# Will this change to a Trainium2 kernel pass its check?

The kernel runs 3 model parts in a row (gptneo, yuan, nllbd) on the 8 cores of one Trainium2 chip. It is written with Tile and Bass and kept as a source tree under src/, which a build step joins into one file. The check builds it, runs it in the instruction-level simulator with the race detector on, and compares the outputs with a reference. The source before the change passes.

## The change

~~~diff
--- a/src/common/layout.py
+++ b/src/common/layout.py
@@ -15,10 +15,10 @@
     **{f"w_{n}": (128 * K + 8 * K * i, 8 * K, "load", "qkv") for i, n in enumerate("qkv")},
     "y0_t": (112 * K, 4 * K, "qkv", "qkv"),
     "sq_junk": (116 * K, 4 * K, "qkv", "qkv"),
-    "qk_s": (116 * K, 2 * K, "rope", "rope"),
-    "qk_cos": (118 * K, 2 * K, "rope", "rope"),
-    "qk_sin": (120 * K, 2 * K, "rope", "rope"),
-    "qk_rot": (122 * K, 2 * K, "rope", "rope"),
+    "qk_s": (136 * K, 2 * K, "rope", "keys2"),
+    "qk_cos": (138 * K, 2 * K, "rope", "keys2"),
+    "qk_sin": (140 * K, 2 * K, "rope", "keys2"),
+    "qk_rot": (142 * K, 2 * K, "rope", "keys2"),
     **{f"k_raw{i}": (152 * K + 8 * K * i, 8 * K, "load", "keys0") for i in range(3)},
     **{f"k_raw{i}": (56 * K - 8 * K * (i - 3), 8 * K, "keys0", "keys1") for i in (3, 4)},
     **{f"k_raw{i}": (152 * K + 8 * K * (i - 5), 8 * K, "sum0", "keys2") for i in (5, 6, 7)},
@@ -38,7 +38,7 @@
     "w_up3": (96 * K, 8 * K, "part", "mlp"),
     "w_down3": (104 * K, 8 * K, "part", "mlp"),
     **{f"w_att3_{i}": (136 * K + 2 * K * i, 2 * K, "values", "cross") for i in range(6)},
-    "mem": (112 * K, 6 * K, "sum1", "memory"),
+    "mem": (112 * K, 6 * K, "values", "memory"),
     "mem_t": (118 * K, 6 * K, "memory", "ln2"),
     "kc_t": (124 * K, 768, "cross", "cross"),
     "vc": (124 * K + 768, 768, "cross", "crossmix"),
@@ -62,10 +62,10 @@
     "y1_blk0": (204 * K, 256, "sum1", "sum1"),
     "y1_blk1": (204 * K + 256, 256, "sum1", "crossmix"),
     "v_new": (206 * K + 512, 1 * K, "qkv", "probs"),
-    "q_bf": (124 * K, 512, "rope", "rope"),
+    "q_bf": (144 * K, 512, "rope", "keys2"),
     "q_t": (204 * K + 512, 512, "qkv", "keys2"),
     "pv_new": (122 * K, 512, "probs", "values"),
-    "dot_junk": (124 * K + 512, 512, "rope", "rope"),
+    "dot_junk": (144 * K + 512, 512, "rope", "keys2"),
     "stat": (205 * K, 256, "load", "final"),
     "rx_gptneo_parts": (176 * K, 4 * K, "load", "final"),
     "rx_gptneo_y": (180 * K, 4 * K, "load", "final"),
@@ -109,8 +109,8 @@
     "y0": (0, 1, "sum0", "sum0"),
     "h_t0": (0, 1, "qkv", "qkv"),
     "h_t1": (1, 1, "qkv", "qkv"),
-    "qk": (2, 1, "qkv", "qkv"),
-    "v": (3, 1, "qkv", "qkv"),
+    "qk": (2, 1, "qkv", "rope"),
+    "v": (3, 1, "qkv", "keys2"),
     "q_t": (0, 1, "rope", "rope"),
     "s_t": (0, 1, "keys2", "probs"),
     "s": (1, 1, "probs", "probs"),
--- a/src/nllbd/weights.py
+++ b/src/nllbd/weights.py
@@ -19,15 +19,15 @@
     env.stream.group(k.rows3, [(k.rows3[:, i, :], row(n)) for i, n in enumerate(("b_o", "b_co", "b_down"))], sync)
 def first(env):
     env.w_att = [env.sbuf(f"w_att3_{i}", [P, KT, P]) for i in range(len(ATT))]
+    env.mem = env.sbuf("mem", [P, RT, D])
     _attention(env, "w_q", "w_k", "w_v")
+    env.stream.load(env.mem, env.ins["nllbd_mem"][:, :].rearrange("(r p) d -> p r d", p=P))
 def second(env, arrived):
     env.stream.hold(arrived)
-    env.mem = env.sbuf("mem", [P, RT, D])
-    env.stream.load(env.mem, env.ins["nllbd_mem"][:, :].rearrange("(r p) d -> p r d", p=P))
     env.w_o3 = _full(env, "w_o", "w_o3")
-    _attention(env, "w_ck", "w_cv", "w_cq")
 def third(env, arrived):
     env.stream.hold(arrived)
+    _attention(env, "w_ck", "w_cv", "w_cq")
     env.w_co3 = _full(env, "w_co", "w_co3")
     env.w_up3 = env.sbuf("w_up3", [P, KT, HID])
     env.stream.load(env.w_up3, _rows(env, "w_up"))
--- a/src/schedule.py
+++ b/src/schedule.py
@@ -35,14 +35,17 @@
             vals.load(c)
         warm(env, k, "warm_qkv", 12)
         q = qkv.project(env, k, y0)
+        qkv.scale(env, k, q)
         cache.turn(5)
         qkv.turn(env, k, q)
+        for c in (6, 7):
+            cache.turn(c)
+        qkv.operand(env, k, q)
         outproj.own_columns(env, y0)
         probs.prepare(env, k)
         outproj.loads(env)
         for c in (6, 7):
             vals.load(c)
-            cache.turn(c)
         env.stream.store(env.outs[0][:, :], y0[:].rearrange("p r f -> p (r f)"))
         s_t = scores.begin(env)
         for c in range(8):
@@ -55,14 +58,14 @@
         mix = vals.run(p)
         sent0 = outproj.partial(env, xch, mix, 0)
         part1 = outproj.partial_sums(env, mix, 1)
-        warm(env, k, "warm_part", 12)
+        warm(env, k, "warm_part", 11)
         y1 = outproj.total(env, k, xch, sent0, 0)
         sent1 = outproj.send(xch, part1, 1)
         nllbd_weights.second(env, y1)
-        warm(env, k, "warm_ln1", 22)
+        warm(env, k, "warm_ln1", 26)
         res, heads = selfattn.run(env, k, xch, y1)
         mem = memory.turn(env, k)
-        warm(env, k, "warm_mix", 6)
+        warm(env, k, "warm_mix", 7)
         nllbd_weights.third(env, heads)
         selfattn.finish(env, k, res, heads)
         memory.keys_values(env, k, mem)
--- a/src/yuan/qkv.py
+++ b/src/yuan/qkv.py
@@ -26,41 +26,41 @@
     out = Query()
     out.qk, out.v_acc, out.rstd, out.rstd_q = qk, v, rstd, rstd_q
     return out
+def scale(env, k, out):
+    out.s = env.sbuf("qk_s", [P, 4, 2, 64], F32)
+    flat = out.s[:].rearrange("p h c e -> p (h c e)")
+    for at, rstd in ((0, out.rstd_q), (256, out.rstd)):
+        env.nc.scalar.activation(out=flat[:, at : at + 256], in_=out.qk[:, at : at + 256], func=ACT.Copy, scale=rstd)
 def turn(env, k, out):
-    nc, qk, v, rstd, rstd_q = env.nc, out.qk, out.v_acc, out.rstd, out.rstd_q
-    s = env.sbuf("qk_s", [P, 4, 2, 64], F32)
-    s_flat = s[:].rearrange("p h c e -> p (h c e)")
-    nc.scalar.activation(out=s_flat[:, 0:256], in_=qk[:, 0:256], func=ACT.Copy, scale=rstd_q)
-    nc.scalar.activation(out=s_flat[:, 256:512], in_=qk[:, 256:512], func=ACT.Copy, scale=rstd)
-    out.v = env.sbuf("v_new", [P, HEADS, P], F32)
-    nc.vector.tensor_scalar(
-        out=out.v[:].rearrange("p h e -> p (h e)"), in0=v[:], scalar1=rstd, scalar2=None, op0=ALU.mult
-    )
-    rot = _turn(env, k, s)
-    q = env.sbuf("q_bf", [P, HEADS, P])
-    nc.vector.tensor_copy(out=q[:], in_=rot[:, 0:2, :])
-    turned = env.psum("q_t", [P, HEADS, P], BF16)
-    for head in range(HEADS):
-        nc.tensor.transpose(turned[:, head, :], q[:, head, :], k.ident[:])
-    out.q_t = env.sbuf("q_t", [P, HEADS, P])
-    nc.vector.tensor_copy(out=out.q_t[:], in_=turned[:])
-    out.s_new = k.stat[:, 32:34]
-    dots = env.sbuf("dot_junk", [P, P], F32)
-    for head in range(HEADS):
-        nc.vector.tensor_tensor_reduce(
-            out=dots[:], in0=rot[:, head, :], in1=rot[:, 2 + head, :], scale=1.0, scalar=0.0, op0=ALU.mult, op1=ALU.add,
-            accum_out=k.stat[:, 32 + head : 33 + head],
-        )
-def _turn(env, k, s):
     nc = env.nc
     cos, sin = env.sbuf("qk_cos", [P, 4, 2, 64], F32), env.sbuf("qk_sin", [P, 4, 2, 64], F32)
     for i, t in enumerate((cos, sin)):
         trig = k.trig[:, i, :].unsqueeze(1).to_broadcast([P, 8, 64])
         nc.vector.tensor_tensor(
-            out=t[:].rearrange("p h c e -> p (h c) e"), in0=s[:].rearrange("p h c e -> p (h c) e"), in1=trig, op=ALU.mult
+            out=t[:].rearrange("p h c e -> p (h c) e"), in0=out.s[:].rearrange("p h c e -> p (h c) e"), in1=trig,
+            op=ALU.mult,
         )
-    rot = env.sbuf("qk_rot", [P, 4, P], F32)
-    nc.vector.tensor_tensor(out=rot[:, :, 0:64], in0=cos[:, :, 0, :], in1=sin[:, :, 1, :], op=ALU.subtract)
-    nc.vector.tensor_tensor(out=rot[:, :, 64:128], in0=cos[:, :, 1, :], in1=sin[:, :, 0, :], op=ALU.add)
-    return rot
+    out.rot = env.sbuf("qk_rot", [P, 4, P], F32)
+    nc.vector.tensor_tensor(out=out.rot[:, :, 0:64], in0=cos[:, :, 0, :], in1=sin[:, :, 1, :], op=ALU.subtract)
+    nc.vector.tensor_tensor(out=out.rot[:, :, 64:128], in0=cos[:, :, 1, :], in1=sin[:, :, 0, :], op=ALU.add)
+    out.q = env.sbuf("q_bf", [P, HEADS, P])
+    nc.vector.tensor_copy(out=out.q[:], in_=out.rot[:, 0:2, :])
+def operand(env, k, out):
+    nc = env.nc
+    turned = env.psum("q_t", [P, HEADS, P], BF16)
+    for head in range(HEADS):
+        nc.tensor.transpose(turned[:, head, :], out.q[:, head, :], k.ident[:])
+    out.q_t = env.sbuf("q_t", [P, HEADS, P])
+    nc.vector.tensor_copy(out=out.q_t[:], in_=turned[:])
+    out.v = env.sbuf("v_new", [P, HEADS, P], F32)
+    nc.vector.tensor_scalar(
+        out=out.v[:].rearrange("p h e -> p (h e)"), in0=out.v_acc[:], scalar1=out.rstd, scalar2=None, op0=ALU.mult
+    )
+    out.s_new = k.stat[:, 32:34]
+    dots = env.sbuf("dot_junk", [P, P], F32)
+    for head in range(HEADS):
+        nc.vector.tensor_tensor_reduce(
+            out=dots[:], in0=out.rot[:, head, :], in1=out.rot[:, 2 + head, :], scale=1.0, scalar=0.0, op0=ALU.mult,
+            op1=ALU.add, accum_out=k.stat[:, 32 + head : 33 + head],
+        )
 
~~~

## Review

The diff moves the rope tiles to offsets 136 K through 144 K and extends PSUM tiles qk and v. The question here is what the placement table in src/common/layout.py says about each tile's offset, size, first phase and last phase.

~~~text
$ cat -n src/common/layout.py | sed -n '1,80p'
1	K = 1024
2	STAGES = (
3	    "load", "norm", "up", "down", "keys0", "sum0", "keys1", "qkv", "rope", "keys2", "probs", "values", "part", "sum1",
4	    "ln1", "self", "selfmix", "memory", "ln2", "cross", "crossmix", "ln3", "mlp", "final",
5	)
6	BUFFERS = {
7	    **{f"g_up{i}": (8 * K * i, 8 * K, "load", "up") for i in range(4)},
8	    **{f"g_down{i}": (32 * K + 8 * K * i, 8 * K, "load", "down") for i in range(4)},
9	    "x0": (104 * K, 2 * K, "load", "norm"),
10	    "x1": (106 * K, 2 * K, "load", "norm"),
11	    "xn": (108 * K, 4 * K, "norm", "norm"),
12	    "h": (112 * K, 4 * K, "norm", "up"),
13	    "hid": (116 * K, 2 * K, "up", "down"),
14	    "part": (118 * K, 4 * K, "down", "sum0"),
15	    **{f"w_{n}": (128 * K + 8 * K * i, 8 * K, "load", "qkv") for i, n in enumerate("qkv")},
16	    "y0_t": (112 * K, 4 * K, "qkv", "qkv"),
17	    "sq_junk": (116 * K, 4 * K, "qkv", "qkv"),
18	    "qk_s": (116 * K, 2 * K, "rope", "rope"),
19	    "qk_cos": (118 * K, 2 * K, "rope", "rope"),
20	    "qk_sin": (120 * K, 2 * K, "rope", "rope"),
21	    "qk_rot": (122 * K, 2 * K, "rope", "rope"),
22	    **{f"k_raw{i}": (152 * K + 8 * K * i, 8 * K, "load", "keys0") for i in range(3)},
23	    **{f"k_raw{i}": (56 * K - 8 * K * (i - 3), 8 * K, "keys0", "keys1") for i in (3, 4)},
24	    **{f"k_raw{i}": (152 * K + 8 * K * (i - 5), 8 * K, "sum0", "keys2") for i in (5, 6, 7)},
25	    **{f"k_t{i}": (64 * K + 8 * K * i, 8 * K, "keys0" if i < 5 else "keys1" if i < 6 else "keys2", "keys2") for i in range(8)},
26	    "s_t": (112 * K, 1 * K, "probs", "probs"),
27	    "p": (113 * K, 1 * K, "probs", "probs"),
28	    "spread": (148 * K, 4 * K, "rope", "probs"),
29	    "p_blk": (118 * K, 4 * K, "probs", "values"),
30	    "zeros": (205 * K + 512, 1 * K, "load", "final"),
31	    **{f"v_raw{i}": (8 * K * i, 8 * K, "qkv", "values") for i in range(8)},
32	    "w_o": (128 * K, 8 * K, "keys2", "sum1"),
33	    "mix_t": (125 * K + 512, 512, "values", "part"),
34	    "yo_part0": (32 * K, 2 * K, "part", "sum1"),
35	    "yo_part1": (34 * K, 2 * K, "part", "sum1"),
36	    "w_o3": (64 * K, 16 * K, "part", "selfmix"),
37	    "w_co3": (80 * K, 16 * K, "part", "crossmix"),
38	    "w_up3": (96 * K, 8 * K, "part", "mlp"),
39	    "w_down3": (104 * K, 8 * K, "part", "mlp"),
40	    **{f"w_att3_{i}": (136 * K + 2 * K * i, 2 * K, "values", "cross") for i in range(6)},
41	    "mem": (112 * K, 6 * K, "sum1", "memory"),
42	    "mem_t": (118 * K, 6 * K, "memory", "ln2"),
43	    "kc_t": (124 * K, 768, "cross", "cross"),
44	    "vc": (124 * K + 768, 768, "cross", "crossmix"),
45	    "rows3": (152 * K, 6 * K, "probs", "final"),
46	    "xn3": (0, 2 * K, "self", "mlp"),
47	    "h3": (2 * K, 2 * K, "self", "mlp"),
48	    "q3_t": (4 * K, 256, "self", "cross"),
49	    "k3_t": (4 * K + 256, 256, "self", "self"),
50	    "v3": (4 * K + 512, 256, "self", "selfmix"),
51	    "mix3": (4 * K + 768, 256, "selfmix", "crossmix"),
52	    "p3": (5 * K, 3 * K, "self", "crossmix"),
53	    "pn3": (8 * K, 1536, "self", "crossmix"),
54	    "pt3": (10 * K, 1536, "selfmix", "crossmix"),
55	    "hid3": (12 * K, 1 * K, "mlp", "mlp"),
56	    "part3": (13 * K, 2 * K, "mlp", "final"),
57	    "blk3": (15 * K, 256, "final", "final"),
58	    "res_b": (16 * K, 2 * K, "mlp", "mlp"),
59	    "x_blk": (203 * K, 512, "load", "sum0"),
60	    "y0_blk": (203 * K + 512, 512, "sum0", "qkv"),
61	    "y0_own": (203 * K, 512, "qkv", "crossmix"),
62	    "y1_blk0": (204 * K, 256, "sum1", "sum1"),
63	    "y1_blk1": (204 * K + 256, 256, "sum1", "crossmix"),
64	    "v_new": (206 * K + 512, 1 * K, "qkv", "probs"),
65	    "q_bf": (124 * K, 512, "rope", "rope"),
66	    "q_t": (204 * K + 512, 512, "qkv", "keys2"),
67	    "pv_new": (122 * K, 512, "probs", "values"),
68	    "dot_junk": (124 * K + 512, 512, "rope", "rope"),
69	    "stat": (205 * K, 256, "load", "final"),
70	    "rx_gptneo_parts": (176 * K, 4 * K, "load", "final"),
71	    "rx_gptneo_y": (180 * K, 4 * K, "load", "final"),
72	    "rx_yuan_parts0": (184 * K, 2 * K, "load", "final"),
73	    "rx_yuan_y0": (186 * K, 2 * K, "load", "final"),
74	    "rx_yuan_parts1": (188 * K, 2 * K, "load", "final"),
75	    "rx_yuan_y1": (190 * K, 2 * K, "load", "final"),
76	    "rx_nllbd_self": (192 * K, 2 * K, "load", "final"),
77	    "rx_nllbd_cross": (194 * K, 2 * K, "load", "final"),
78	    "rx_nllbd_parts": (196 * K, 2 * K, "load", "final"),
79	    "rx_nllbd_y": (198 * K, 2 * K, "load", "final"),
80	    "ident": (200 * K, 256, "load", "final"),
~~~

The table gives w_k at 136 K and w_v at 144 K, both ending in stage qkv, spread at 148 K, and six w_att3 tiles from 136 K starting in values; the moved rope tiles lie on w_k and w_v bytes. The question is what the rest of the table and the PSUM banks say.

~~~text
$ cat -n src/common/layout.py | sed -n '80,150p'
80	    "ident": (200 * K, 256, "load", "final"),
81	    "ident_f": (200 * K + 256, 512, "load", "final"),
82	    "ident_8": (200 * K + 768, 256, "load", "final"),
83	    "ones": (201 * K, 256, "load", "final"),
84	    "ones_8": (201 * K + 256, 256, "load", "final"),
85	    "causal": (201 * K + 512, 256, "load", "final"),
86	    "place": (201 * K + 768, 32, "load", "probs"),
87	    "vecs1": (201 * K + 800, 32, "load", "up"),
88	    "vecs3": (201 * K + 832, 64, "load", "final"),
89	    "gains": (202 * K, 192, "load", "final"),
90	    "gains3": (202 * K + 192, 192, "load", "final"),
91	    "trig": (202 * K + 384, 512, "load", "rope"),
92	    "row_down": (122 * K, 512, "load", "sum0"),
93	    "vec_rows1": (122 * K + 512, 256, "load", "load"),
94	    "gains_b": (122 * K + 768, 96, "load", "load"),
95	    "trig_b": (123 * K, 256, "load", "load"),
96	    "vec_rows3": (158 * K, 256, "probs", "probs"),
97	    "gains3_b": (158 * K + 256, 96, "probs", "probs"),
98	}
99	BANKS = {
100	    "vec_t1": (2, 1, "load", "load"),
101	    "trig_t": (3, 1, "load", "load"),
102	    "vec_t3": (4, 1, "probs", "probs"),
103	    "x_t0": (0, 1, "norm", "norm"),
104	    "x_t1": (1, 1, "norm", "norm"),
105	    "up0": (2, 1, "up", "up"),
106	    "up1": (3, 1, "up", "up"),
107	    **{f"down{i}": (4 + i, 1, "down", "down") for i in range(4)},
108	    **{f"k_t{i}": (4 + i, 1, "keys0", "keys2") for i in range(4)},
109	    "y0": (0, 1, "sum0", "sum0"),
110	    "h_t0": (0, 1, "qkv", "qkv"),
111	    "h_t1": (1, 1, "qkv", "qkv"),
112	    "qk": (2, 1, "qkv", "qkv"),
113	    "v": (3, 1, "qkv", "qkv"),
114	    "q_t": (0, 1, "rope", "rope"),
115	    "s_t": (0, 1, "keys2", "probs"),
116	    "s": (1, 1, "probs", "probs"),
117	    **{f"p_t{i}": ((2, 5, 6, 7)[i], 1, "probs", "probs") for i in range(4)},
118	    "mix": (3, 1, "values", "part"),
119	    "yo0": (4, 1, "part", "part"),
120	    "yo1": (5, 1, "part", "part"),
121	    "yo2": (6, 1, "part", "part"),
122	    "yo3": (7, 1, "part", "part"),
123	    "mem_t0": (0, 1, "memory", "memory"),
124	    "mem_t1": (1, 1, "memory", "memory"),
125	    "mem_t2": (4, 1, "memory", "memory"),
126	    "kc": (5, 1, "ln2", "cross"),
127	    "vc": (2, 1, "ln2", "cross"),
128	    "y1": (3, 1, "sum1", "sum1"),
129	    "res0": (6, 1, "self", "mlp"),
130	    "res1": (7, 1, "self", "mlp"),
131	    "x3_t0": (0, 1, "self", "self"),
132	    "x3_t1": (1, 1, "self", "self"),
133	    "q3": (2, 1, "self", "self"),
134	    "k3": (3, 1, "self", "self"),
135	    "v3": (4, 1, "self", "self"),
136	    "s3_0": (5, 1, "self", "self"),
137	    "s3_1": (0, 1, "selfmix", "selfmix"),
138	    "p3_t": (1, 1, "selfmix", "selfmix"),
139	    "mix3": (2, 1, "selfmix", "selfmix"),
140	    "y1b": (4, 1, "crossmix", "crossmix"),
141	    "c_t0": (0, 1, "cross", "cross"),
142	    "c_t1": (1, 1, "cross", "cross"),
143	    "cq": (3, 1, "cross", "cross"),
144	    "cs_0": (0, 1, "crossmix", "crossmix"),
145	    "cs_1": (1, 1, "crossmix", "crossmix"),
146	    "cp_t": (5, 1, "crossmix", "crossmix"),
147	    "cmix": (3, 1, "crossmix", "crossmix"),
148	    "m_t0": (0, 1, "mlp", "mlp"),
149	    "m_t1": (2, 1, "mlp", "mlp"),
150	    "hid3_0": (3, 1, "mlp", "mlp"),
~~~

The rest of the table puts qk in bank 2 and v in bank 3, mix in bank 3 from values, p_t0 in bank 2 from probs. The question here is in which order the parts of the unchanged program run, and where the reordered parts stand, in src/schedule.py.

~~~text
$ cat -n src/schedule.py | sed -n '1,80p'
1	from src.common import consts, exchange
2	from src.common.warm import prepare, warm
3	from src.gptneo import combine, down, prologue, up
4	from src.nllbd import cross, final, memory, mlp, selfattn
5	from src.nllbd import weights as nllbd_weights
6	from src.yuan import keys, outproj, probs, qkv, scores, values
7	def run(env):
8	    with env.tc.manual_schedule(), exchange.Exchange(env) as xch:
9	        k = consts.loads(env)
10	        cache = keys.Keys(env, k)
11	        vals = values.Values(env, k)
12	        prologue.loads(env)
13	        for c in range(3):
14	            cache.load(c)
15	        qkv.loads(env)
16	        consts.own_columns(env, k)
17	        consts.build(env, k)
18	        prepare(env, k)
19	        h = prologue.norm(env, k)
20	        k.vecs1.finish(k)
21	        consts.trig(env, k)
22	        hid = up.run(env, k, h)
23	        part = down.run(env, hid)
24	        for c in (3, 4):
25	            cache.load(c)
26	        parts = combine.send(env, xch, part)
27	        for c in range(3):
28	            cache.turn(c)
29	        for c in (5, 6, 7):
30	            cache.load(c)
31	        y0 = combine.total(env, k, xch, parts)
32	        for c in (3, 4):
33	            cache.turn(c)
34	        for c in range(6):
35	            vals.load(c)
36	        warm(env, k, "warm_qkv", 12)
37	        q = qkv.project(env, k, y0)
38	        cache.turn(5)
39	        qkv.turn(env, k, q)
40	        outproj.own_columns(env, y0)
41	        probs.prepare(env, k)
42	        outproj.loads(env)
43	        for c in (6, 7):
44	            vals.load(c)
45	            cache.turn(c)
46	        env.stream.store(env.outs[0][:, :], y0[:].rearrange("p r f -> p (r f)"))
47	        s_t = scores.begin(env)
48	        for c in range(8):
49	            scores.chunk(env, q, cache, s_t, c)
50	        nllbd_weights.small(env, k)
51	        p = probs.run(env, k, q, s_t)
52	        k.gains3.finish()
53	        k.vecs3.finish(k)
54	        nllbd_weights.first(env)
55	        mix = vals.run(p)
56	        sent0 = outproj.partial(env, xch, mix, 0)
57	        part1 = outproj.partial_sums(env, mix, 1)
58	        warm(env, k, "warm_part", 12)
59	        y1 = outproj.total(env, k, xch, sent0, 0)
60	        sent1 = outproj.send(xch, part1, 1)
61	        nllbd_weights.second(env, y1)
62	        warm(env, k, "warm_ln1", 22)
63	        res, heads = selfattn.run(env, k, xch, y1)
64	        mem = memory.turn(env, k)
65	        warm(env, k, "warm_mix", 6)
66	        nllbd_weights.third(env, heads)
67	        selfattn.finish(env, k, res, heads)
68	        memory.keys_values(env, k, mem)
69	        heads = cross.run(env, k, xch, res, mem)
70	        y1b = outproj.total(env, k, xch, sent1, 1)
71	        for i, y in enumerate((y1, y1b)):
72	            env.stream.store(env.outs[1][:, i * 1024 : (i + 1) * 1024], y[:].rearrange("p r f -> p (r f)"))
73	        warm(env, k, "warm_csoft", 12)
74	        cross.finish(env, k, res, heads)
75	        warm(env, k, "warm_ln3", 9)
76	        part = mlp.run(env, k, res)
77	        warm(env, k, "warm_last", 13)
78	        final.run(env, k, xch, part)
~~~

The change moves loads of mem and of the cross attention weights between first, second and third, of which second and third call env.stream.hold. The question here is what queue the stream uses and what hold waits for.

~~~text
$ cat -n src/common/stream.py | sed -n '1,26p'
1	RING = 10
2	SHORT = 1024
3	class Stream:
4	    def __init__(self, tc):
5	        self.tc, self.nc = tc, tc.nc
6	        self.sems = [tc.alloc_semaphore(f"stream{i}") for i in range(RING)]
7	        self.count = 0
8	        self.groups = 0
9	    def load(self, tile, src, dst=None, longest=None):
10	        self.loads(tile, [(tile[:] if dst is None else dst, src)], longest)
11	    def loads(self, tile, pairs, longest=None):
12	        sem = self.sems[self.count % RING]
13	        self.count += 1
14	        with self.tc.tile_critical(name=f"load{self.count}", done={(sem, 16 * len(pairs)): [tile[:]]}):
15	            for dst, src in pairs:
16	                self.nc.sync.dma_start(out=dst, in_=src, max_dma_last_dim=longest).then_inc(sem, 16)
17	    def hold(self, tile):
18	        self.nc.sync.keepalive_nop([self.nc.sync.lower_ap(tile[:])])
19	    def group(self, tile, pairs, engine):
20	        sem = self.tc.alloc_semaphore(f"small{self.groups}")
21	        self.groups += 1
22	        with self.tc.tile_critical(name=f"small{self.groups}", done={(sem, 16 * len(pairs)): [tile[:]]}):
23	            for dst, src in pairs:
24	                engine.dma_start(out=dst, in_=src).then_inc(sem, 16)
25	    def store(self, dst, src):
26	        return self.nc.sync.dma_start(out=dst, in_=src)
~~~

The schedule shows cache.turn(5) before qkv.turn, which the change splits into scale, turn and operand. The question here is which engine ran each part before the change and where w_k, w_v, qk and v are opened and last read in src/yuan/qkv.py.

~~~text
$ cat -n src/yuan/qkv.py | sed -n '1,65p'
1	from src.common.env import ACT, ALU, BF16, F32, P
2	from src.common.norm import rms_scale
3	from src.common.stream import SHORT
4	from src.common.turn import turn_columns
5	from src.yuan.config import D, EPS, HEADS, KT, SCALE
6	class Query:
7	    pass
8	def loads(env):
9	    env.w_qkv = []
10	    for n in "qkv":
11	        w = env.sbuf("w_" + n, [P, KT, 256])
12	        env.stream.load(w, env.ins["yuan_w_" + n][:, :].rearrange("(p j) n -> p j n", p=P), longest=SHORT)
13	        env.w_qkv.append(w)
14	def project(env, k, y0):
15	    nc = env.nc
16	    flat = y0[:].rearrange("p r f -> p (r f)")
17	    junk = env.sbuf("sq_junk", [P, D])
18	    rstd, rstd_q = rms_scale(env, k.stat, junk[:], flat, D, EPS, SCALE)
19	    h = env.sbuf("y0_t", [P, KT, P])
20	    turn_columns(env, k, h, flat, ("h_t0", "h_t1"), k.gains["yuan_g_a"])
21	    qk, v = env.psum("qk", [P, 512]), env.psum("v", [P, 256])
22	    for j in range(KT):
23	        for acc, w in zip((qk[:, 0:256], qk[:, 256:512], v[:]), env.w_qkv):
24	            first = j == 0 and w is not env.w_qkv[1]
25	            nc.tensor.matmul(acc, h[:, j, :], w[:, j, :], start=first, stop=j == KT - 1, skip_group_check=True)
26	    out = Query()
27	    out.qk, out.v_acc, out.rstd, out.rstd_q = qk, v, rstd, rstd_q
28	    return out
29	def turn(env, k, out):
30	    nc, qk, v, rstd, rstd_q = env.nc, out.qk, out.v_acc, out.rstd, out.rstd_q
31	    s = env.sbuf("qk_s", [P, 4, 2, 64], F32)
32	    s_flat = s[:].rearrange("p h c e -> p (h c e)")
33	    nc.scalar.activation(out=s_flat[:, 0:256], in_=qk[:, 0:256], func=ACT.Copy, scale=rstd_q)
34	    nc.scalar.activation(out=s_flat[:, 256:512], in_=qk[:, 256:512], func=ACT.Copy, scale=rstd)
35	    out.v = env.sbuf("v_new", [P, HEADS, P], F32)
36	    nc.vector.tensor_scalar(
37	        out=out.v[:].rearrange("p h e -> p (h e)"), in0=v[:], scalar1=rstd, scalar2=None, op0=ALU.mult
38	    )
39	    rot = _turn(env, k, s)
40	    q = env.sbuf("q_bf", [P, HEADS, P])
41	    nc.vector.tensor_copy(out=q[:], in_=rot[:, 0:2, :])
42	    turned = env.psum("q_t", [P, HEADS, P], BF16)
43	    for head in range(HEADS):
44	        nc.tensor.transpose(turned[:, head, :], q[:, head, :], k.ident[:])
45	    out.q_t = env.sbuf("q_t", [P, HEADS, P])
46	    nc.vector.tensor_copy(out=out.q_t[:], in_=turned[:])
47	    out.s_new = k.stat[:, 32:34]
48	    dots = env.sbuf("dot_junk", [P, P], F32)
49	    for head in range(HEADS):
50	        nc.vector.tensor_tensor_reduce(
51	            out=dots[:], in0=rot[:, head, :], in1=rot[:, 2 + head, :], scale=1.0, scalar=0.0, op0=ALU.mult, op1=ALU.add,
52	            accum_out=k.stat[:, 32 + head : 33 + head],
53	        )
54	def _turn(env, k, s):
55	    nc = env.nc
56	    cos, sin = env.sbuf("qk_cos", [P, 4, 2, 64], F32), env.sbuf("qk_sin", [P, 4, 2, 64], F32)
57	    for i, t in enumerate((cos, sin)):
58	        trig = k.trig[:, i, :].unsqueeze(1).to_broadcast([P, 8, 64])
59	        nc.vector.tensor_tensor(
60	            out=t[:].rearrange("p h c e -> p (h c) e"), in0=s[:].rearrange("p h c e -> p (h c) e"), in1=trig, op=ALU.mult
61	        )
62	    rot = env.sbuf("qk_rot", [P, 4, P], F32)
63	    nc.vector.tensor_tensor(out=rot[:, :, 0:64], in0=cos[:, :, 0, :], in1=sin[:, :, 1, :], op=ALU.subtract)
64	    nc.vector.tensor_tensor(out=rot[:, :, 64:128], in0=cos[:, :, 1, :], in1=sin[:, :, 0, :], op=ALU.add)
65	    return rot
~~~

The qkv source shows the old turn running ACT copies from qk, then vector and tensor work. The change moves _attention for w_ck, w_cv and w_cq to third and the mem load to first. The question here is how src/nllbd/weights.py opens the six w_att3 tiles and in what order they are indexed.

~~~text
$ cat -n src/nllbd/weights.py | sed -n '1,35p'
1	from src.common.consts import Gains, Vectors
2	from src.common.env import P
3	from src.nllbd.config import ATT, D, GAINS, HID, KT, MT, RT, VECS
4	def _rows(env, name):
5	    return env.ins["nllbd_" + name][:, :].rearrange("(p j) n -> p j n", p=P)
6	def _attention(env, *names):
7	    for name in names:
8	        i = ATT.index(name)
9	        env.stream.load(env.w_att[i], _rows(env, name))
10	def _full(env, name, tile):
11	    t = env.sbuf(tile, [P, KT, D])
12	    env.stream.load(t, env.ins["nllbd_" + name][:, :].rearrange("(r p) n -> p r n", p=P))
13	    return t
14	def small(env, k):
15	    sync, row = env.nc.sync, lambda name: env.ins["nllbd_" + name][:].rearrange("(o n) -> o n", o=1)
16	    k.gains3 = Gains(env, "gains3", [("nllbd_" + n, KT) for n in GAINS], sync)
17	    k.vecs3 = Vectors(env, "vecs3", [("nllbd_" + n, width) for n, width in VECS], sync)
18	    k.rows3 = env.sbuf("rows3", [1, 3, D])
19	    env.stream.group(k.rows3, [(k.rows3[:, i, :], row(n)) for i, n in enumerate(("b_o", "b_co", "b_down"))], sync)
20	def first(env):
21	    env.w_att = [env.sbuf(f"w_att3_{i}", [P, KT, P]) for i in range(len(ATT))]
22	    _attention(env, "w_q", "w_k", "w_v")
23	def second(env, arrived):
24	    env.stream.hold(arrived)
25	    env.mem = env.sbuf("mem", [P, RT, D])
26	    env.stream.load(env.mem, env.ins["nllbd_mem"][:, :].rearrange("(r p) d -> p r d", p=P))
27	    env.w_o3 = _full(env, "w_o", "w_o3")
28	    _attention(env, "w_ck", "w_cv", "w_cq")
29	def third(env, arrived):
30	    env.stream.hold(arrived)
31	    env.w_co3 = _full(env, "w_co", "w_co3")
32	    env.w_up3 = env.sbuf("w_up3", [P, KT, HID])
33	    env.stream.load(env.w_up3, _rows(env, "w_up"))
34	    env.w_down3 = env.sbuf("w_down3", [P, MT, D])
35	    env.stream.load(env.w_down3, env.ins["nllbd_w_down"][:, :].rearrange("(m p) n -> p m n", p=P))
~~~

Each stream.load takes one of ten ring semaphores, and the listed order q, k, v, mem, o3, ck, cv, cq, co3 stays the same while mem is issued earlier and the cross weights later. The p tile at 113 K lies on bytes of mem, which takes 112 K to 118 K and is now loaded earlier. The question here is which engines write and read spread, s_t, p and p_blk, and what probs.prepare does between qkv.turn and the score chunks in src/yuan/probs.py.

~~~text
$ cat -n src/yuan/probs.py | sed -n '1,63p'
1	from src.common.env import ACT, ALU, AXIS, F32, P
2	from src.common.softmax import exp_row, minus_max
3	from src.common.turn import copy
4	from src.yuan.config import GROUPS, HEADS, SEQS, SUB, U
5	class Probs:
6	    pass
7	def prepare(env, k):
8	    nc = env.nc
9	    k.spread = env.sbuf("spread", [P, HEADS, U, SEQS, HEADS, SUB])
10	    nc.gpsimd.memset(k.spread[:].rearrange("p k u a h s -> p (k u a h s)"), 0.0)
11	    k.place = env.sbuf("place", [P, SEQS], F32)
12	    nc.vector.tensor_reduce(
13	        out=k.place[:], in_=k.ident_f[:].rearrange("p (i a) -> p a i", a=SEQS), axis=AXIS.X, op=ALU.add
14	    )
15	def run(env, k, q, s_t):
16	    nc, stat = env.nc, k.stat
17	    turned = env.sbuf("s_t", [P, HEADS, P], F32)
18	    nc.vector.tensor_copy(out=turned[:], in_=s_t[:])
19	    s = env.psum("s", [P, HEADS, P])
20	    for head in range(HEADS):
21	        nc.tensor.transpose(s[:, head, :], turned[:, head, :], k.ident_f[:])
22	    shift, total, new, inv = stat[:, 34:36], stat[:, 36:38], stat[:, 38:40], stat[:, 40:42]
23	    minus_max(env, shift, s[:], q.s_new)
24	    p = env.sbuf("p", [P, HEADS, P], F32)
25	    for head in range(HEADS):
26	        exp_row(env, p[:, head, :], s[:, head, :], shift[:, head : head + 1], total[:, head : head + 1])
27	    nc.vector.tensor_tensor(out=new, in0=q.s_new, in1=shift, op=ALU.add)
28	    nc.scalar.activation(out=new, in_=new, func=ACT.Exp)
29	    nc.vector.tensor_tensor(out=total, in0=total, in1=new, op=ALU.add)
30	    nc.vector.reciprocal(out=inv, in_=total)
31	    nc.vector.tensor_tensor(out=new, in0=new, in1=inv, op=ALU.mult)
32	    placed = stat[:, 42:50].rearrange("p (h a) -> p h a", h=HEADS)
33	    for head in range(HEADS):
34	        nc.vector.tensor_scalar(
35	            out=placed[:, head, :], in0=k.place[:], scalar1=inv[:, head : head + 1], scalar2=None, op0=ALU.mult
36	        )
37	    for head in range(HEADS):
38	        nc.vector.tensor_tensor(
39	            out=k.spread[:, head, :, :, head, :],
40	            in0=p[:, head, :].rearrange("p (u s) -> p u s", u=U).unsqueeze(2).to_broadcast([P, U, SEQS, SUB]),
41	            in1=placed[:, head, :].unsqueeze(1).unsqueeze(3).to_broadcast([P, U, SEQS, SUB]),
42	            op=ALU.mult,
43	        )
44	    out = Probs()
45	    out.pv = env.sbuf("pv_new", [P, HEADS, P])
46	    for head in range(HEADS):
47	        nc.scalar.activation(
48	            out=out.pv[:, head, :], in_=q.v[:, head, :], func=ACT.Copy, scale=new[:, head : head + 1]
49	        )
50	    out.blk = env.sbuf("p_blk", [P, U, GROUPS, SEQS * HEADS])
51	    for b in range(U // 2):
52	        bank = env.psum(f"p_t{b}", [P, 2, HEADS, P])
53	        for u in range(2):
54	            for head in range(HEADS):
55	                nc.tensor.matmul(
56	                    bank[:, u, head, :], k.spread[:, head, 2 * b + u, :, :, :].rearrange("p a h s -> p (a h s)"),
57	                    k.ident[:], start=True, stop=True,
58	                )
59	        copy(
60	            env, b, out.blk[:, 2 * b : 2 * b + 2, :, :].rearrange("p u i (a h) -> p u (i a) h", h=HEADS),
61	            bank[:].rearrange("p u h b -> p u b h"),
62	        )
63	    return out
~~~

The schedule file opens a manual_schedule block around the whole program, so program order of the instructions on each engine likely matters. The question is which pages in docs/ describe offsets.

~~~text
$ grep -rnE 'done=|manual_schedule|overlap.*(tile|offset)|offset=' docs
(library or docs, not printed)
~~~

The search pointed to docs/trainium-docs/programming-models/02-tile.md, lines 48 to 65 for offsets. The hazards named so far are the shared bytes at 136 K and 112 K. The question is how Tile treats overlapping offset tiles.

~~~text
$ cat -n docs/trainium-docs/programming-models/02-tile.md | sed -n '44,68p'
(library or docs, not printed)
~~~

The page showed that tiles placed with offset= may overlap, and that the first write of such a tile is held back until every tile written before it on the same bytes has been used for the last time. The cross weights are now loaded in third, after memory.turn and before memory.keys_values. The question is which weights memory.turn and memory.keys_values read, and where they use mem, in src/nllbd/memory.py.

~~~text
$ cat -n src/nllbd/memory.py | sed -n '1,31p'
1	from src.common.env import BF16, P
2	from src.common.turn import copy, scale_shift
3	from src.nllbd.config import KT, MEM, RT
4	class Memory:
5	    pass
6	def turn(env, k):
7	    out = Memory()
8	    out.turned = env.sbuf("mem_t", [P, KT, MEM])
9	    for r in range(RT):
10	        bank = env.psum(f"mem_t{r}", [P, KT, P], BF16)
11	        cols = env.mem[:, r, :].rearrange("t (p j) -> t j p", j=KT)
12	        for j in range(KT):
13	            env.nc.tensor.transpose(bank[:, j, :], cols[:, j, :], k.ident[:])
14	        copy(env, r, out.turned[:, :, r * P : (r + 1) * P], bank[:])
15	    return out
16	def keys_values(env, k, mem):
17	    nc = env.nc
18	    mem.kc, mem.vc = env.psum("kc", [P, MEM]), env.psum("vc", [P, RT, P])
19	    for j in range(KT):
20	        nc.tensor.matmul(mem.kc[:], env.w_att[4][:, j, :], mem.turned[:, j, :], start=j == 0, stop=j == KT - 1)
21	    for r in range(RT):
22	        for j in range(KT):
23	            nc.tensor.matmul(
24	                mem.vc[:, r, :], mem.turned[:, j, r * P : (r + 1) * P], env.w_att[5][:, j, :],
25	                start=j == 0, stop=j == KT - 1,
26	            )
27	def store(env, k, mem):
28	    mem.k_t = env.sbuf("kc_t", [P, MEM])
29	    scale_shift(env, 1, mem.k_t[:], mem.kc[:], None, k.vecs3["nllbd_b_ck"])
30	    mem.v = env.sbuf("vc", [P, RT, P])
31	    env.nc.vector.tensor_copy(out=mem.v[:], in_=mem.vc[:])
~~~

Those lines showed memory.turn reads mem and none of the attention weights, and keys_values reads w_att 4 and 5 after third. The question is which tiles scores.begin and scores.chunk open and read in src/yuan/scores.py, since s_t takes bank 0 directly after the moved q_t transposes.

~~~text
$ cat -n src/yuan/scores.py | sed -n '1,11p'
1	from src.common.env import P
2	from src.yuan.config import CHUNK, G, HEADS, SEQS
3	def begin(env):
4	    return env.psum("s_t", [P, HEADS, P])
5	def chunk(env, q, keys, s_t, c):
6	    for i in range(CHUNK):
7	        for g in range(G):
8	            b, head = SEQS * (c * CHUNK + i) + g // HEADS, g % HEADS
9	            env.nc.tensor.matmul(
10	                s_t[:, head, b : b + 1], keys.k_t[c][:, i, g, :], q.q_t[:, head, b : b + 1], start=True, stop=True
11	            )
~~~

The score chunks write bank 0 from k_t and q.q_t and touch none of the moved rope tiles. The six attention tiles are filled by name through ATT.index, and memory reads tiles 4 and 5. The question is which lines of src/ use w_att, env.mem, ATT or q.v, to see any reader that comes ahead of its load.

~~~text
$ grep -rnE 'w_att|env\.mem|ATT\b|\.v_acc|q\.v|\.rot\b' src
src/nllbd/selfattn.py:10:    q = attend.project_t(env, "q3", env.w_att[0], h)
src/nllbd/selfattn.py:12:    kk = attend.project_t(env, "k3", env.w_att[1], h)
src/nllbd/selfattn.py:17:        nc.tensor.matmul(vv[:], h[:, j, :], env.w_att[2][:, j, :], start=j == 0, stop=j == KT - 1)
src/nllbd/cross.py:5:    q = attend.project_t(env, "cq", env.w_att[3], h)
src/nllbd/config.py:11:ATT = ("w_q", "w_k", "w_v", "w_cq", "w_ck", "w_cv")
src/nllbd/memory.py:11:        cols = env.mem[:, r, :].rearrange("t (p j) -> t j p", j=KT)
src/nllbd/memory.py:20:        nc.tensor.matmul(mem.kc[:], env.w_att[4][:, j, :], mem.turned[:, j, :], start=j == 0, stop=j == KT - 1)
src/nllbd/memory.py:24:                mem.vc[:, r, :], mem.turned[:, j, r * P : (r + 1) * P], env.w_att[5][:, j, :],
src/nllbd/weights.py:3:from src.nllbd.config import ATT, D, GAINS, HID, KT, MT, RT, VECS
src/nllbd/weights.py:8:        i = ATT.index(name)
src/nllbd/weights.py:9:        env.stream.load(env.w_att[i], _rows(env, name))
src/nllbd/weights.py:21:    env.w_att = [env.sbuf(f"w_att3_{i}", [P, KT, P]) for i in range(len(ATT))]
src/nllbd/weights.py:25:    env.mem = env.sbuf("mem", [P, RT, D])
src/nllbd/weights.py:26:    env.stream.load(env.mem, env.ins["nllbd_mem"][:, :].rearrange("(r p) d -> p r d", p=P))
src/common/layout.py:40:    **{f"w_att3_{i}": (136 * K + 2 * K * i, 2 * K, "values", "cross") for i in range(6)},
src/yuan/probs.py:48:            out=out.pv[:, head, :], in_=q.v[:, head, :], func=ACT.Copy, scale=new[:, head : head + 1]
src/yuan/qkv.py:27:    out.qk, out.v_acc, out.rstd, out.rstd_q = qk, v, rstd, rstd_q
src/yuan/qkv.py:30:    nc, qk, v, rstd, rstd_q = env.nc, out.qk, out.v_acc, out.rstd, out.rstd_q
~~~

The last lines showed ATT order q, k, v, cq, ck, cv, and tiles 3 to 5 read in cross.py and memory.py. The question left for the run is whether the changed kernel matches the reference without a race or a cycle of waits.

## Verdict

1. The change moves the rope tiles to 136 K through 145 K, splits qkv.turn into scale, turn and operand, turns keys 6 and 7 before operand, loads mem in first and the cross weights in third.
2. SBUF at 136 K: w_k and w_v have their last use in project (qkv.py 22 to 25). The w_att3 tiles are written from first, after operand. By the Tile page their first writes wait until the previous tiles on the same bytes have been used for the last time; these uses stand earlier in the program, so likely no cycle. spread starts at 148 K, dot_junk ends at 145 K.
3. mem at 112 K to 118 K meets k_t6, s_t and p. Their reads stand in scores.chunk and probs.run (probs.py 18 to 43), before first; p_blk starts at 118 K.
4. PSUM: qk and v keep banks 2 and 3 until scale and operand; p_t0 and mix come later; keys use banks 4 to 7; q_t and s_t follow each other in bank 0.
5. Load order stays q, k, v, mem, w_o, ck, cv, cq, so ring slots are unchanged.
6. memory.turn reads mem; memory.py 20 to 25 and cross.py 5 read cross weights after third.
7. Heaviest risk: a cycle through the earlier mem load on the sync queue. It waits for work written earlier, so likely none. Open: turn.py and the lowering of the collectives were not read; weighed as small.

Forecast: passes.

## The check

~~~text
tile_stack_gptneo_yuan_nllbd.py: 33 modules, 1143 lines
Relative error of output 0 in the simulator: 2.730e-03
Relative error of output 1 in the simulator: 4.047e-03
Relative error of output 2 in the simulator: 6.748e-03
1 passed
~~~

## What the pass rests on

The verdict run passed, with errors 2.730e-03, 4.047e-03 and 6.748e-03 on outputs 0 to 2. It does not show why. The question of this run is whether safety rests on the new place of qk_rot, which operand now reads after cache.turn(7) has written k_t7 at 120 K to 128 K.

The move of qk_rot to 142 K likely guards the new order: operand reads rot for the dots after cache.turn(7), and k_t7 takes 120 K to 128 K. Put back at 122 K with stages rope to rope, qk_rot shares bytes with k_t7. The first write of k_t7 then waits for the last use of qk_rot, and that use stands behind copies into k_t7 in the written order. At least one of these copies likely runs on the vector engine ahead of the dots, so the two should wait on each other at the build.

~~~diff
--- a/src/common/layout.py
+++ b/src/common/layout.py
@@ -18,7 +18,7 @@
     "qk_s": (136 * K, 2 * K, "rope", "keys2"),
     "qk_cos": (138 * K, 2 * K, "rope", "keys2"),
     "qk_sin": (140 * K, 2 * K, "rope", "keys2"),
-    "qk_rot": (142 * K, 2 * K, "rope", "keys2"),
+    "qk_rot": (122 * K, 2 * K, "rope", "rope"),
     **{f"k_raw{i}": (152 * K + 8 * K * i, 8 * K, "load", "keys0") for i in range(3)},
     **{f"k_raw{i}": (56 * K - 8 * K * (i - 3), 8 * K, "keys0", "keys1") for i in (3, 4)},
     **{f"k_raw{i}": (152 * K + 8 * K * (i - 5), 8 * K, "sum0", "keys2") for i in (5, 6, 7)},
~~~

Deadlock: Tile's scheduler likely refuses the build, because the first write of k_t7 waits for the dots that read qk_rot, and those dots stand later on the vector engine.

~~~text
tile_stack_gptneo_yuan_nllbd.py: 33 modules, 1143 lines
E   concourse.bass_interp.DeadlockException: Deadlock detected!
E   Tile k_t7_987 (needed by I-997, InstTensorCopy from src/common/turn.py:30) is waiting for a slot of tag 'k_t7' (without tag= or offset=, a tile's tag is its name) of pool 'arena' (bufs=1); live tiles on the bytes of that tag's free slots: qk_rot_941.
E   If tiles on the same bytes must be live at the same time, give one of them other bytes, for example with offset= or a larger ring window.
Core 0 deadlocked waiting for tile slot k_t7_987 (space=SB, bytes=1048576, tag=Some("k_t7_arena_95")) in I-997
Core 0 deadlocked waiting for tile slot k_t7_987 (space=SB, bytes=1048576, tag=Some("k_t7_arena_95")) in I-1007
(cores stuck: [0]; every core's waits and its program are in check.log)
1 failed
~~~

## Why

In the changed src/schedule.py, operand comes after cache.turn(7), and its dots in src/yuan/qkv.py read qk_rot. With qk_rot at 142 K in src/common/layout.py, off the 120 K to 128 K of k_t7, the kernel passed. With that one line put back at 122 K, Tile's scheduler stopped the build: k_t7, needed by a copy in src/common/turn.py, waited for a slot while qk_rot, whose dots come later in the written order, was live on bytes of k_t7. The runs do not isolate the other moved tiles, the longer PSUM stages or the reordered loads. Here qk_rot and k_t7 held on shared bytes with the dots before cache.turn(7), as in the source before the change, and on separate bytes with the dots after it, but failed on shared bytes with the dots after it.

Read before the verdict: src/common/layout.py:1-80, src/common/layout.py:80-150, src/schedule.py:1-80, src/common/stream.py:1-26, src/yuan/qkv.py:1-65, src/nllbd/weights.py:1-35, src/yuan/probs.py:1-63, docs/trainium-docs/programming-models/02-tile.md:44-68, src/nllbd/memory.py:1-31, src/yuan/scores.py:1-11.
